# Will this change to a Trainium2 kernel pass its check?

The kernel runs 3 model parts in a row (retnet, t5enc, opt) on the 8 cores of one Trainium2 chip. It is written with Tile and Bass and kept as a source tree under src/, which a build step joins into one file. The check builds it, runs it in the instruction-level simulator with the race detector on, and compares the outputs with a reference. The source before the change passes.

## The change

~~~diff
--- a/src/retnet/layer.py
+++ b/src/retnet/layer.py
@@ -17,6 +17,7 @@
         env.stream.start()
         env.vectors.turn()
         self.angle_rows, self.angles, self.fade, self.res, self.turned = angle_rows, None, None, {}, {}
+        self.scaled = {}
         self.keys, self.values = [], []
     def place(self, c):
         return Place(c, c.index, c.index)
@@ -38,6 +39,7 @@
             start.append(tables.start_fade(env) if not start else None)
         extras = [lambda: residual_of(first), fade, lambda: residual_of(second), fade, lambda: env.consts.more(env)]
         yield from self.turn(second, BETWEEN, extras)
+        self.scaled_angles(second)
         for _ in env.vectors.groups[1:]:
             env.vectors.turn()
             yield BETWEEN
@@ -54,15 +56,20 @@
             if extras:
                 extras.pop(0)()
             yield wait
-        self.angles = self.angles or tables.angles(env, self.angle_rows)
-        cos, sin = tables.scaled_angles(env, self.angles[c], stats.along_rows(env, scale, c), c)
-        self.turned[c] = h, scale, cos, sin
+        self.turned[c] = h, scale
+    def scaled_angles(self, c):
+        if c not in self.scaled:
+            env = self.env
+            self.angles = self.angles or tables.angles(env, self.angle_rows)
+            along = stats.along_rows(env, self.turned[c][1], c)
+            self.scaled[c] = tables.scaled_angles(env, self.angles[c], along, c)
+        return self.scaled[c]
     def line(self, c, hand_over):
         env, place = self.env, self.place(c)
         yield lambda: len(self.keys) == c.index and c in self.turned
-        h, scale, cos, sin = self.turned[c]
+        h, scale = self.turned[c]
         env.before_send(56)
-        q, k, val, gate = yield from qkvg.run(env, h, scale, cos, sin, c)
+        q, k, val, gate = yield from qkvg.run(env, h, scale, lambda: self.scaled_angles(c), c)
         self.keys.append(k)
         self.values.append(val)
         env.before_send(12)
--- a/src/retnet/qkvg.py
+++ b/src/retnet/qkvg.py
@@ -3,7 +3,7 @@
 from src.common.linear import accumulate, tiles_by_token
 from src.common.weights import Rows
 from src.retnet import config
-def turned(env, name, area, h, cos, sin, chunk):
+def turned(env, name, area, h, angles, chunk):
     nc, n = env.nc, chunk.size
     yield from env.stream.wait([name])
     weight = env.stream.get(name)
@@ -13,6 +13,7 @@
         pairs = [(weight[:, k, first : config.DK : 2], h[:, k, :]) for k in range(KT)]
         accumulate(env, banks[-1][:, 0:n], pairs)
     even, odd = banks
+    cos, sin = angles()
     out = env.tile(f"{area}_{chunk.index}", [P, 2, n], BF)
     for i, (a, b, op) in enumerate(((even, odd, ALU.subtract), (odd, even, ALU.add))):
         left, right = env.tile("ret_turn", [P, n], F32), env.tile("ret_turn", [P, n], F32)
@@ -33,9 +34,9 @@
     yield from tiles_by_token(env, "lin", tokens, weight, config.DV, chunk.blocks, evacuate)
     env.stream.done(*weight.names)
     return out
-def run(env, h, scale, cos, sin, chunk):
-    q = yield from turned(env, "ret.q.0", "ret_q", h, cos, sin, chunk)
-    k = yield from turned(env, "ret.k.0", "ret_k", h, cos, sin, chunk)
+def run(env, h, scale, angles, chunk):
+    q = yield from turned(env, "ret.q.0", "ret_q", h, angles, chunk)
+    k = yield from turned(env, "ret.k.0", "ret_k", h, angles, chunk)
     val = yield from by_token(env, "ret.v", "ret_val", h, scale, ACT.Copy, chunk)
     gate = yield from by_token(env, "ret.g", "ret_gate", h, scale, ACT.Silu, chunk)
     return q, k, val, gate
~~~

## Review

The diff moves the angle scaling out of turn() in src/retnet/layer.py into a cached scaled_angles, called after turn(second) and inside qkvg.turned. In which order do turn and line run in src/retnet/layer.py?

~~~text
$ cat -n src/retnet/layer.py | sed -n '1,80p'
1	from src.common import output, project, residual, stats
2	from src.common.dims import J, P
3	from src.common.env import BF
4	from src.common.exchange import Place
5	from src.retnet import config, inputs, mlp, qkvg, retention, tables
6	BETWEEN = 4000
7	class Layer:
8	    def __init__(self, env):
9	        self.env = env
10	        first, second = config.CHUNKS
11	        env.vectors.load(env.nc.sync)
12	        self.rows = {first: inputs.load_blocks(env, first)}
13	        env.stream.start(2)
14	        angle_rows = tables.load_angles(env)
15	        env.stream.start(2)
16	        self.rows[second] = inputs.load_blocks(env, second)
17	        env.stream.start()
18	        env.vectors.turn()
19	        self.angle_rows, self.angles, self.fade, self.res, self.turned = angle_rows, None, None, {}, {}
20	        self.keys, self.values = [], []
21	    def place(self, c):
22	        return Place(c, c.index, c.index)
23	    def inputs(self):
24	        env = self.env
25	        env.before_send(0)
26	        first, second = config.CHUNKS
27	        yield from self.turn(first, 0, ())
28	        core = env.nc.gpsimd.partition_id()
29	        own = {c: inputs.load_own(env, c, core) for c in config.CHUNKS}
30	        for _ in env.vectors.groups[1:]:
31	            env.vectors.load(env.nc.gpsimd)
32	        yield 2 * BETWEEN
33	        def residual_of(c):
34	            self.res[c] = inputs.own_features(env, c, own[c])
35	        def fade(start=[]):
36	            if start:
37	                self.fade = tables.finish_fade(env, start[0])
38	            start.append(tables.start_fade(env) if not start else None)
39	        extras = [lambda: residual_of(first), fade, lambda: residual_of(second), fade, lambda: env.consts.more(env)]
40	        yield from self.turn(second, BETWEEN, extras)
41	        for _ in env.vectors.groups[1:]:
42	            env.vectors.turn()
43	            yield BETWEEN
44	    def turn(self, c, between, extras):
45	        env, extras = self.env, list(extras)
46	        h = env.exchange.feature_view(self.place(c))
47	        steps = inputs.turn(env, h, c, self.rows[c], between)
48	        while True:
49	            try:
50	                wait = next(steps)
51	            except StopIteration as end:
52	                scale = end.value
53	                break
54	            if extras:
55	                extras.pop(0)()
56	            yield wait
57	        self.angles = self.angles or tables.angles(env, self.angle_rows)
58	        cos, sin = tables.scaled_angles(env, self.angles[c], stats.along_rows(env, scale, c), c)
59	        self.turned[c] = h, scale, cos, sin
60	    def line(self, c, hand_over):
61	        env, place = self.env, self.place(c)
62	        yield lambda: len(self.keys) == c.index and c in self.turned
63	        h, scale, cos, sin = self.turned[c]
64	        env.before_send(56)
65	        q, k, val, gate = yield from qkvg.run(env, h, scale, cos, sin, c)
66	        self.keys.append(k)
67	        self.values.append(val)
68	        env.before_send(12)
69	        yield lambda: self.fade is not None and c in self.res
70	        mix = yield from retention.run(env, q, self.keys, self.values, gate, self.fade, c)
71	        res = self.res[c]
72	        arrivals = yield from project.partial(env, "ret.o", mix, 2, place, c)
73	        scale = yield from residual.add_and_send(env, place, arrivals, res, res, "ret.g_m", config.EPS, c)
74	        env.before_send(19)
75	        arrivals = yield from mlp.run(env, h, scale, place, c)
76	        out = env.tile(f"out_{c.index}", [P, J, c.size], BF)
77	        yield from residual.add(env, place, arrivals, res, out)
78	        hand_over(out)
79	        yield 20_000
80	        yield from output.deliver(env, out, c, 0, 20_000)
~~~

The diff calls angles() in src/retnet/qkvg.py after two banks are accumulated and before they are read. How are the two banks allocated there, and what reads them?

~~~text
$ cat -n src/retnet/qkvg.py | sed -n '1,45p'
1	from src.common.dims import KT, P
2	from src.common.env import ACT, ALU, BF, F32
3	from src.common.linear import accumulate, tiles_by_token
4	from src.common.weights import Rows
5	from src.retnet import config
6	def turned(env, name, area, h, cos, sin, chunk):
7	    nc, n = env.nc, chunk.size
8	    yield from env.stream.wait([name])
9	    weight = env.stream.get(name)
10	    banks = []
11	    for first in (0, 1):
12	        banks.append(env.bank("wide"))
13	        pairs = [(weight[:, k, first : config.DK : 2], h[:, k, :]) for k in range(KT)]
14	        accumulate(env, banks[-1][:, 0:n], pairs)
15	    even, odd = banks
16	    out = env.tile(f"{area}_{chunk.index}", [P, 2, n], BF)
17	    for i, (a, b, op) in enumerate(((even, odd, ALU.subtract), (odd, even, ALU.add))):
18	        left, right = env.tile("ret_turn", [P, n], F32), env.tile("ret_turn", [P, n], F32)
19	        nc.vector.tensor_tensor(left[:], a[:, 0:n], cos[:], ALU.mult)
20	        nc.vector.tensor_tensor(right[:], b[:, 0:n], sin[:], ALU.mult)
21	        nc.vector.tensor_tensor(out[:, i, :], left[:], right[:], op)
22	    env.stream.done(name)
23	    yield 0
24	    return out
25	def by_token(env, name, area, h, scale, func, chunk):
26	    weight = Rows(env.stream, name, KT, 8)
27	    out = env.tile(f"{area}_{chunk.index}", [P, len(chunk.blocks), config.DV], BF)
28	    def evacuate(i, block, bank):
29	        if func != ACT.Copy:
30	            env.other_table()
31	        env.nc.scalar.activation(out[:, i, :], bank, func, scale=scale[:, i : i + 1])
32	    tokens = lambda block: [h[:, k, block.here] for k in range(KT)]
33	    yield from tiles_by_token(env, "lin", tokens, weight, config.DV, chunk.blocks, evacuate)
34	    env.stream.done(*weight.names)
35	    return out
36	def run(env, h, scale, cos, sin, chunk):
37	    q = yield from turned(env, "ret.q.0", "ret_q", h, cos, sin, chunk)
38	    k = yield from turned(env, "ret.k.0", "ret_k", h, cos, sin, chunk)
39	    val = yield from by_token(env, "ret.v", "ret_val", h, scale, ACT.Copy, chunk)
40	    gate = yield from by_token(env, "ret.g", "ret_gate", h, scale, ACT.Silu, chunk)
41	    return q, k, val, gate
~~~

The diff calls stats.along_rows, tables.scaled_angles and tables.angles at a new moment. Where are these functions defined, and who else calls them in src?

~~~text
$ grep -rnE 'along_rows|scaled_angles|def angles|tables\.angles|angle_rows' src
src/retnet/layer.py:14:        angle_rows = tables.load_angles(env)
src/retnet/layer.py:19:        self.angle_rows, self.angles, self.fade, self.res, self.turned = angle_rows, None, None, {}, {}
src/retnet/layer.py:57:        self.angles = self.angles or tables.angles(env, self.angle_rows)
src/retnet/layer.py:58:        cos, sin = tables.scaled_angles(env, self.angles[c], stats.along_rows(env, scale, c), c)
src/retnet/tables.py:14:def angles(env, loaded):
src/retnet/tables.py:23:def scaled_angles(env, tables, along, chunk):
src/common/stats.py:5:def along_rows(env, column, chunk):
~~~

The lines of src/retnet/qkvg.py show turned allocates two banks of kind wide and reads them only after angles() in the change. The grep points to src/retnet/tables.py lines 14 and 23. Which banks and tiles do angles and scaled_angles take?

~~~text
$ cat -n src/retnet/tables.py | sed -n '1,60p'
1	from src.common.dims import P
2	from src.common.env import ACT, ALU, BF, F32
3	from src.common.evac import copy
4	from src.common.transpose import transpose_blocks
5	from src.retnet import config
6	from concourse import mybir
7	BLOCKS = config.TOKENS // P
8	def load_angles(env):
9	    out = []
10	    for name in ("retnet_cos", "retnet_sin"):
11	        out.append(env.tile("trig_rows", [P, BLOCKS, P], BF))
12	        env.nc.sync.dma_start(out=out[-1][:], in_=env.ins[name].rearrange("(b p) f -> p b f", p=P))
13	    return out
14	def angles(env, loaded):
15	    out = {c: [] for c in config.CHUNKS}
16	    for rows in loaded:
17	        for c in config.CHUNKS:
18	            turned = transpose_blocks(env, "wide", [rows[:, b.start // P, :] for b in c.blocks])
19	            tile = env.tile(f"ret_angles_{c.index}", [P, c.size], BF)
20	            copy(env, tile[:].rearrange("p (b q) -> p b q", q=P), turned)
21	            out[c].append(tile)
22	    return out
23	def scaled_angles(env, tables, along, chunk):
24	    out = []
25	    for name, table in zip(("ret_cos", "ret_sin"), tables):
26	        tile = env.tile(f"{name}_{chunk.index}", [P, chunk.size], F32)
27	        env.nc.vector.tensor_tensor(tile[:], table[:], along, ALU.mult)
28	        out.append(tile)
29	    return out
30	def start_fade(env):
31	    nc = env.nc
32	    decay = env.tile("ret_bn", [P, 1], BF)
33	    nc.gpsimd.dma_start(out=decay[:], in_=env.ins["retnet_log_decay"][0:1].partition_broadcast(P))
34	    decay32 = env.tile("ret_bn", [P, 1], F32)
35	    nc.vector.tensor_copy(decay32[:], decay[:])
36	    gap = env.tile("fade_gap", [P, config.TOKENS], mybir.dt.int32)
37	    nc.gpsimd.iota(gap[:], pattern=[[1, config.TOKENS]], base=0, channel_multiplier=-1)
38	    out = env.tile("ret_fade", [P, config.TOKENS], F32)
39	    nc.vector.tensor_scalar(out[:], gap[:], 0.0, None, ALU.max)
40	    env.exp_table()
41	    nc.scalar.activation(out[:], out[:], ACT.Exp, scale=decay32[:])
42	    return out
43	def finish_fade(env, out):
44	    nc = env.nc
45	    nc.vector.tensor_scalar(out[:], out[:], config.KEY_SCALE, None, ALU.mult)
46	    nc.gpsimd.affine_select(
47	        out[:], out[:], pattern=[[1, config.TOKENS]], compare_op=ALU.is_ge, fill=0.0, base=0, channel_multiplier=-1
48	    )
49	    return out
~~~

The grep points to src/common/stats.py line 5 for along_rows, called from the moved scaled_angles. Which bank does it take, and what does it read of the scale column?

~~~text
$ cat -n src/common/stats.py | sed -n '1,40p'
1	from src.common.dims import CORES, D, J, P
2	from src.common.env import ALU, BF, F32
3	from src.common.linear import accumulate
4	from src.common.roots import inverse_root
5	def along_rows(env, column, chunk):
6	    c, bank = env.consts, env.bank("small")
7	    for i, b in enumerate(chunk.blocks):
8	        diag = env.tile("diag", [P, P], F32)
9	        env.nc.vector.tensor_scalar(diag[:], c.ident32[:], column[:, i : i + 1], None, ALU.mult)
10	        env.matmul(bank[:, b.here], c.ones32[:], diag[:])
11	    return bank[:, 0 : chunk.size]
12	def sum_rows(env, tiles, chunk):
13	    env.exchange.claim(env.exchange.row_buffer())
14	    bank, row = env.bank("small"), env.tile("stat_row", [1, 1, chunk.size], F32)
15	    accumulate(env, bank[0:1, 0 : chunk.size], [(env.consts.ones[:, 0:1], tile) for tile in tiles])
16	    env.nc.vector.tensor_copy(row[:, 0, :], bank[0:1, 0 : chunk.size])
17	    return row
18	def total(env, every, chunk):
19	    bank = env.bank("small")
20	    env.matmul(bank[:, 0 : chunk.size], env.consts.ones32[0:CORES, :], every[:, 0, :])
21	    return bank[:, 0 : chunk.size]
22	def squares(env, x, chunk):
23	    square = env.tile(f"square_{chunk.index}", [P, J, chunk.size], BF)
24	    env.nc.vector.tensor_tensor(square[:], x, x, ALU.mult)
25	    return [square[:, j, :] for j in range(J)]
26	class Scale:
27	    def __init__(self, env, every, eps, chunk):
28	        self.env, self.every, self.eps, self.chunk = env, every, eps, chunk
29	        self.made = {}
30	    def inverse_root(self, out, source):
31	        inverse_root(self.env, out, source, 1.0 / D, self.eps)
32	    def with_tile(self):
33	        line = self.line()
34	        return self.made["line"], line
35	    def line(self):
36	        if "line" not in self.made:
37	            self.made["line"] = self.env.tile(f"scale_{self.chunk.index}", [P, self.chunk.size], F32)
38	            self.inverse_root(self.made["line"][:], total(self.env, self.every, self.chunk))
39	        return self.made["line"][:]
40	    def column(self, block, rows):
~~~

The banks of kind wide in src/retnet/qkvg.py line 12 stay unread across angles(). Where is bank defined, and who takes banks in src?

~~~text
$ grep -rnE '\.bank\(|def bank|"wide"|wide=|ret_turn|ret_cos|ret_sin' src
src/retnet/inputs.py:24:            turned = transpose_blocks(env, "wide", [rows[:, q * P : (q + 1) * P] for q in range(k, k + HALF)])
src/retnet/inputs.py:41:        turned = transpose_blocks(env, "wide", [rows[:, j * P : (j + 1) * P] for j in range(J)])
src/retnet/tables.py:18:            turned = transpose_blocks(env, "wide", [rows[:, b.start // P, :] for b in c.blocks])
src/retnet/tables.py:25:    for name, table in zip(("ret_cos", "ret_sin"), tables):
src/retnet/mlp.py:15:        bank, pre = env.bank("lin"), env.tile("ret_turn", [P, n], F32)
src/retnet/plan.py:7:            [(f"ret_angles_{c}", 768, 2), (f"ret_cos_{c}", 1536, 1), (f"ret_sin_{c}", 1536, 1)],
src/retnet/plan.py:24:    Shared([("ret_turn", 1536, 3)], [("x_junk", 4096, 1)], [("fade_gap", 3072, 1)]),
src/retnet/retention.py:16:        bank = env.bank("ret_scores")
src/retnet/retention.py:32:        bank = env.bank("ret_mix")
src/retnet/retention.py:43:        turned = transpose_blocks(env, "wide", [gated[:, e * P : (e + 1) * P] for e in range(config.KV_TILES)])
src/retnet/qkvg.py:12:        banks.append(env.bank("wide"))
src/retnet/qkvg.py:18:        left, right = env.tile("ret_turn", [P, n], F32), env.tile("ret_turn", [P, n], F32)
src/common/transpose.py:5:    bank = env.bank(area, [P, 1024], BF)
src/common/stats.py:6:    c, bank = env.consts, env.bank("small")
src/common/stats.py:14:    bank, row = env.bank("small"), env.tile("stat_row", [1, 1, chunk.size], F32)
src/common/stats.py:19:    bank = env.bank("small")
src/common/stats.py:47:            bank = env.bank("small")
src/common/output.py:79:        turned = transpose_blocks(env, "wide", [mine[:, j, b.here] for j in range(J)])
src/common/arena.py:22:    def bank(self, area, shape=(P, 512), dtype=mybir.dt.float32, name=None):
src/common/project.py:22:            banks = [env.bank("wide") for _ in range(AT_ONCE)]
src/common/project.py:36:    bank = env.bank("wide")
src/common/vectors.py:17:        turned = env.bank("small", [P, 1024], BF)
src/common/env.py:24:    def bank(self, area, shape=(128, 512), dtype=F32, name=None):
src/common/env.py:25:        return self.arena.bank(area, shape, dtype, name)
src/common/env.py:46:            bank = self.bank("lin")
src/common/linear.py:13:        bank = env.bank(area)
src/common/linear.py:21:        bank = env.bank(area)
src/common/attention.py:16:    bank, last = env.bank("lin"), plan.sees(chunk.blocks[-1])
src/layout.py:63:    "wide": (2, 1, 4),
src/opt/norm.py:49:        bank = self.env.bank("small")
src/opt/attention.py:10:    bank, known = env.bank("opt_scores"), min(made, n)
src/opt/qkv.py:33:        bank = env.bank("lin")[rows, 0 : config.QKV]
src/t5enc/mlp.py:18:        banks = [env.bank("lin") for _ in both]
src/t5enc/attention.py:11:    bank = env.bank("t5_scores", [P, len(keys), 512])
~~~

The lines show angles fills four transposes from kind wide, between the accumulation of even and odd and their reads, and the grep shows the wide entry at src/layout.py line 63. Which banks and slots do its three numbers give?

~~~text
$ cat -n src/layout.py | sed -n '20,95p'
20	    ("vectors_1", 256, 1),
21	    ("vectors_2", 256, 1),
22	    ("exact_0", 32, 1),
23	    ("exact_1", 128, 1),
24	    ("exact_2", 128, 1),
25	    ("eps", 32, 2),
26	    ("dev_rows_0", 768, 1),
27	    ("dev_rows_2", 768, 1),
28	    ("stat_rows_0", 1536, 1),
29	    ("stat_rows_1", 1536, 1),
30	    ("stat_rows_2", 1536, 1),
31	    ("stat_row", 1536, 2),
32	    ("square_0", 1536, 1),
33	    ("square_1", 1536, 1),
34	    ("column_0", 32, 1),
35	    ("column_1", 32, 1),
36	    ("top", 32, 16),
37	    ("diag", 512, 1),
38	    ("scale_0", 1536, 1),
39	    ("scale_1", 1536, 1),
40	    *((f"send_{c}_{j}", 384 if c == 2 else 768, 1) for c in range(3) for j in range(2)),
41	    ("rows_out_0", 1536, 1),
42	    ("rows_out_1", 1536, 1),
43	    ("out_0", 1536, 1),
44	    ("out_1", 1536, 1),
45	    ("res_0", 3072, 1),
46	    ("res_1", 3072, 1),
47	    ("h_0", 12416, 1),
48	    ("met_0", 12288, 1),
49	]
50	_PARTS = [("part_0", 6144, 1), ("part_1", 6144, 1)]
51	SBUF, _at = stack(0, *_COMMON)
52	_parts, _end = stack(_at, *_PARTS)
53	_early, _early_end = stack(_at, *retnet.EARLY)
54	assert _early_end <= _end
55	_layers = [stack(_end, *areas) for areas in (retnet.AREAS, t5enc.AREAS, opt.AREAS)]
56	assert _layers[2][1] <= stack(_end, *t5enc.BEFORE_OPT)[1]
57	_second, LOW = stack(max(end for _, end in _layers), ("h_1", 12416, 1), ("met_1", 12288, 1))
58	for _areas in (_parts, _early, _second, *(areas for areas, _ in _layers)):
59	    SBUF |= _areas
60	LOW_LATE = _layers[2][1]
61	BANKS = {
62	    "lin": (0, 1, 2),
63	    "wide": (2, 1, 4),
64	    "ret_scores": (2, 1, 2),
65	    "ret_mix": (4, 1, 2),
66	    "t5_scores": (2, 2, 2),
67	    "t5_turn": (6, 1, 2),
68	    "opt_scores": (2, 1, 3),
69	    "opt_turn": (5, 1, 2),
70	    "small": (7, 1, 1),
71	}
72	def add_loads(stream, ins, t5_done):
73	    loads = opt.loads(ins)
74	    stream.add(retnet.loads(ins) + t5enc.loads(ins) + loads[: opt.EARLY], LOW)
75	    for load in loads[opt.EARLY :]:
76	        load.when = t5_done
77	    stream.add(loads[opt.EARLY :], LOW_LATE)
78	def vectors(ins):
79	    (first, second), (third, last) = retnet.vectors(ins), opt.vectors(ins)
80	    return [first, second + t5enc.vectors(ins) + third, last]
~~~

The grep points to src/common/arena.py line 22 for bank. How are slots numbered, and what does a bank request do there?

~~~text
$ cat -n src/common/arena.py | sed -n '1,75p'
1	from concourse import mybir
2	from src.common.dims import BANK, P
3	class Area:
4	    def __init__(self, pool, base, slot, count):
5	        self.pool, self.base, self.slot, self.count, self.turn = pool, base, slot, count, 0
6	    def tile(self, shape, dtype, name):
7	        size = mybir.dt.size(dtype)
8	        for n in shape[1:]:
9	            size *= n
10	        assert size <= self.slot, (name, size, self.slot)
11	        at = self.base + self.turn % self.count * self.slot
12	        self.turn += 1
13	        return self.pool.tile(list(shape), dtype, name=name, offset=at)
14	class Arena:
15	    def __init__(self, tc, ctx, sbuf, banks):
16	        self.pool = pool = ctx.enter_context(tc.sbuf_pool(name="arena", bufs=1))
17	        psum = ctx.enter_context(tc.psum_pool(name="banks", bufs=1))
18	        self.sbuf = {k: Area(pool, *v) for k, v in sbuf.items()}
19	        self.banks = {k: Area(psum, first * BANK, width * BANK, n) for k, (first, width, n) in banks.items()}
20	    def tile(self, area, shape, dtype, name=None):
21	        return self.sbuf[area].tile(shape, dtype, name or area)
22	    def bank(self, area, shape=(P, 512), dtype=mybir.dt.float32, name=None):
23	        return self.banks[area].tile(shape, dtype, name or area)
24	class Shared:
25	    def __init__(self, *lists):
26	        self.lists = lists
27	def stack(base, *rows):
28	    out = {}
29	    for row in rows:
30	        if isinstance(row, Shared):
31	            stacks = [stack(base, *rows) for rows in row.lists]
32	            for areas, _ in stacks:
33	                out |= areas
34	            base = max(end for _, end in stacks)
35	            continue
36	        name, slot, count = row
37	        assert slot % 32 == 0, name
38	        out[name] = (base, slot, count)
39	        base += slot * count
40	    return out, base
~~~

The grep shows that ret_angles, ret_cos, ret_sin and ret_turn are placed in src/retnet/plan.py lines 7 and 24. What shares memory with them and with trig_rows, now that trig_rows is read later?

~~~text
$ cat -n src/retnet/plan.py | sed -n '1,60p'
1	from src.common.arena import Shared
2	from src.common.dims import KT
3	from src.common.weights import by_rows, rows
4	def _line(c, blocks):
5	    return [
6	        Shared(
7	            [(f"ret_angles_{c}", 768, 2), (f"ret_cos_{c}", 1536, 1), (f"ret_sin_{c}", 1536, 1)],
8	            [(f"ret_faded_{c}", blocks * 768, 1)],
9	            [(f"ret_mixT_{c}", 3072, 1)],
10	        ),
11	        (f"ret_q_{c}", 1536, 1),
12	        (f"ret_k_{c}", 1536, 1),
13	        (f"ret_val_{c}", 3072, 1),
14	        (f"ret_gate_{c}", 3072, 1),
15	        Shared([(f"ret_mix_{c}", 2048, 3)], [(f"ret_hid_{c}", 3072, 1)], [(f"ret_own_{c}", 1536, 1)]),
16	        (f"ret_cols_{c}", 32, 4),
17	    ]
18	AREAS = [
19	    *_line(0, 3),
20	    Shared(_line(1, 6), [("trig_rows", 1536, 2)]),
21	    ("ret_fade", 3072, 1),
22	    ("ret_gated", 1024, 2),
23	    ("ret_bn", 32, 4),
24	    Shared([("ret_turn", 1536, 3)], [("x_junk", 4096, 1)], [("fade_gap", 3072, 1)]),
25	]
26	EARLY = [("x_rows", 4096, 3)]
27	def loads(ins):
28	    w = {k.removeprefix("retnet_w_"): v for k, v in ins.items() if k.startswith("retnet_w_")}
29	    return (
30	        by_rows("ret.q", w["q"], KT)
31	        + by_rows("ret.k", w["k"], KT)
32	        + by_rows("ret.v", w["v"], 8)
33	        + by_rows("ret.g", w["g"], 8)
34	        + by_rows("ret.o", w["o"], 2)
35	        + by_rows("ret.up", w["up"], 8)
36	        + by_rows("ret.down", w["down"], 2)
37	    )
38	def vectors(ins):
39	    return [(["ret.g_a"], rows(ins["retnet_g_a"]))], [(["ret.g_m"], rows(ins["retnet_g_m"]))]
~~~

src/layout.py line 63 and src/common/arena.py line 11 place wide at banks 2 to 5 with four slots in rotation, so even and odd plus four transposes from tables.angles make six requests. Which generator driver orders inputs against line, deciding whether angles is first built inside qkvg.turned?

~~~text
$ grep -rnE '\.inputs\(|\.line\(|next\(|heap|def (wait|before_send|run|drive)|residual_of|CHUNKS =|HALF =' src
src/retnet/config.py:3:CHUNKS = chunks(TOKENS, 384)
src/retnet/layer.py:33:        def residual_of(c):
src/retnet/layer.py:39:        extras = [lambda: residual_of(first), fade, lambda: residual_of(second), fade, lambda: env.consts.more(env)]
src/retnet/layer.py:50:                wait = next(steps)
src/retnet/inputs.py:9:HALF = KT // 2
src/retnet/mlp.py:8:def run(env, h, scale, place, chunk):
src/retnet/mlp.py:20:            nc.vector.tensor_tensor(pre[:], bank[:, 0:n], scale.line(), ALU.mult)
src/retnet/retention.py:25:def run(env, q, keys, values, gate, fade, chunk):
src/retnet/qkvg.py:36:def run(env, h, scale, cos, sin, chunk):
src/schedule.py:7:def run(env):
src/schedule.py:16:    one = [line(first, c, (0, c), None, lambda l, _, give, c=c: l.line(c, give)) for c in CHUNKS]
src/schedule.py:17:    two = [line(second, c, (1, c), (0, c), lambda l, x, give, c=c: l.line(c, x, give)) for c in CHUNKS]
src/schedule.py:19:    three = [line(third, c, None, start, lambda l, x, _, c=c: l.line(c, x)) for c in OPT_CHUNKS]
src/schedule.py:21:    lines = [("inputs", first.inputs()), *named("opt", three), *named("retnet", one), *named("t5enc", two)]
src/common/stats.py:33:        line = self.line()
src/common/section.py:9:    def next(self):
src/common/section.py:13:        env, nc, (pe, act, dve) = self.env, self.env.nc, self.next()
src/common/section.py:30:        env, nc, (pe, act, dve) = self.env, self.env.nc, self.next()
src/common/section.py:40:        env, nc, (pe, act, dve) = self.env, self.env.nc, self.next()
src/common/output.py:83:        i = next(i for i, b in enumerate(blocks) if b.start <= start < b.stop)
src/common/stream.py:56:        return self.env.now >= self.next_time() and self.begin_next()
src/common/stream.py:67:    def begin_next(self):
src/common/stream.py:76:        return self.begin_next()
src/common/stream.py:78:        at = next(i for i, load in enumerate(self.waiting) if load.name == name)
src/common/stream.py:105:    def wait(self, names):
src/common/weave.py:21:    def run(self, lines):
src/common/weave.py:32:            wait = next(entry.line)
src/common/env.py:35:    def before_send(self, microseconds):
src/common/attention.py:18:        first = next(b for b in chunk.blocks if plan.sees(b) > r)
src/common/attention.py:28:def run(env, plan, chunk, finish):
src/opt/config.py:3:CHUNKS = chunks(TOKENS, 192)
src/opt/mlp.py:8:def run(env, layer, h, folded, scale, sums, place, chunk):
src/opt/mlp.py:19:        nc.vector.tensor_tensor(pre[:], bank[:, 0:n], scale.line(), ALU.mult)
src/opt/attention.py:17:def run(env, folded, mask, q, keys, values, chunk):
src/opt/qkv.py:9:def run(env, layer, h, folded, scale, keys, values, chunk):
src/opt/qkv.py:21:            nc.vector.tensor_tensor(pre[:], bank[:, 0:n], scale.line(), ALU.mult)
src/t5enc/config.py:3:CHUNKS = chunks(TOKENS, 384)
src/t5enc/mlp.py:8:def run(env, h, scale, place, chunk):
src/t5enc/mlp.py:25:                nc.vector.tensor_tensor(pre[:], bank[:, 0:n], scale.line(), ALU.mult)
src/t5enc/attention.py:18:def run(env, bias, q, keys, values, chunk):
(43 lines in all)
~~~

src/common/arena.py line 13 hands each tile an explicit offset and line 12 only turns a counter. What does the Tile library do when a tile overlaps one that is used later?

~~~text
$ grep -rnE '(overlap|releas|deadlock|cycle|overwrit).*(tile|slot|pool|offset)|(tile|slot|pool|offset).*(overlap|releas|deadlock|overwrit)' docs
(library or docs, not printed)
~~~

The documentation grep pointed to 02-tile.md lines 48 and 246: overlapping hand-placed tiles still get waits, and a release depends on each accessor. The src grep showed src/schedule.py line 21 naming inputs beside the lines, and src/common/weave.py line 32 advancing them. How does weave choose which generator to advance?

~~~text
$ cat -n src/common/weave.py | sed -n '1,60p'
1	from dataclasses import dataclass
2	from typing import Any
3	SLACK = 1500
4	class Soon(float):
5	    pass
6	class Arrival(float):
7	    pass
8	class SoonArrival(Soon, Arrival):
9	    pass
10	@dataclass
11	class Line:
12	    name: str
13	    line: Any
14	    wait: Any = 0.0
15	    soon: bool = False
16	    slack: float = 0.0
17	    left: float = 0.0
18	class Weaver:
19	    def __init__(self, env, side):
20	        self.env, self.side = env, side
21	    def run(self, lines):
22	        lines = [Line(name, line) for name, line in lines]
23	        while lines:
24	            entry = self.choose(lines)
25	            if not self.step(entry):
26	                lines.remove(entry)
27	            self.side.pace()
28	    def step(self, entry):
29	        env, before = self.env, self.env.now
30	        env.line = entry
31	        try:
32	            wait = next(entry.line)
33	        except StopIteration:
34	            return False
35	        entry.left -= env.now - before
36	        entry.wait = wait if callable(wait) else env.now + wait
37	        entry.soon, entry.slack = isinstance(wait, Soon), SLACK * isinstance(wait, Arrival)
38	        return True
39	    def choose(self, lines):
40	        env, timed = self.env, []
41	        while not timed:
42	            for entry in lines:
43	                if callable(entry.wait) and entry.wait():
44	                    entry.wait = env.now
45	            timed = [e for e in lines if not callable(e.wait)]
46	            if not timed and not self.side.hurry():
47	                raise RuntimeError(f"stuck: {[(e.name, e.wait.__qualname__) for e in lines]}")
48	        first = min(e.wait for e in timed)
49	        while (time := self.side.next_time()) < first:
50	            if time > env.now:
51	                env.keep_warm(time - env.now)
52	                env.now = time
53	            if not self.side.pace():
54	                break
55	        if first > env.now:
56	            env.keep_warm(first - env.now)
57	            env.now = first
58	        ready = [e for e in timed if e.wait <= env.now]
59	        ready = [e for e in ready if e.wait + e.slack <= env.now] or ready
60	        return min(ready, key=lambda e: (not e.soon, e.left))
~~~

The lines show weave advances ready generators by wait, slack, soon and left; the moment ret.q.0 becomes available was not shown, so the order stays weighed as likely. Hazards: wide bank reuse by tables.angles, the single small bank, trig_rows against ret_angles_1 and ret_cos_1, and line ordering. Do the six wide requests make a cycle?

## Verdict

1. The change moves tables.angles and scaled_angles out of Layer.turn. For the first chunk they now run at the call angles() in qkvg.turned, after both wide banks are filled and before VectorE reads them.
2. Before, layer.py lines 57-62 built the angles before the line could take its banks.
3. tables.py lines 16-18 make four transposes (two tables, two chunks), and transpose.py line 5 takes a bank for each. layout.py line 63 gives wide four slots, banks 2-5; arena.py line 11 rotates them without a check. Even and odd plus four is six, so the third transpose lands on even and the fourth on odd. Both are read afterwards, at qkvg.py lines 19-20.
4. Tile makes a first write on old bytes wait for the old tile's users. The third transpose would wait for the multiply of even, which needs cos, scaled from the table; the sin multiply needs the table copied from that same transpose. This is a cycle.
5. It needs line 0 to reach angles() before turn(second) ends. layer.py lines 32 and 40 delay inputs by 8000 and by further steps of 4000; the arrival of ret.q.0 was not read. Open, likely fires.
6. The small bank is read at once by scaled_angles, tables.py line 27. The wait in layer.py line 62 keeps line 1 behind turned[1]; later lifetimes of trig_rows against its region were not fully traced. Open, lighter.

Forecast: deadlock.

## The check

~~~text
tile_stack_retnet_t5enc_opt.py: 49 modules, 1957 lines
E   concourse.bass_interp.DeadlockException: Deadlock detected!
E   Tile ret_o_1_733 (needed by I-19341, InstRemoteWaitInc from src/common/stream.py:97) is waiting for a slot of tag 'offset=151008 bytes=8192 bufs=1 align_bytes=32' of pool 'arena' (bufs=1); all of that tag's slots are held by ret_q_0_139.
E   Tile wide_343 (needed by I-344, InstMatmult from src/common/env.py:51) is waiting for a slot of tag 'offset=8192 bytes=2048 bufs=1 align_bytes=32' of pool 'banks' (bufs=1); all of that tag's slots are held by wide_297.
E   If the tiles on a line above must be live at the same time, raise bufs= for their tag or give some of them another tag.
E   If tiles on the same bytes must be live at the same time, give one of them other bytes, for example with offset= or a larger ring window.
Core 0 deadlocked waiting for tile slot ret_o_1_733 (space=SB, bytes=1048576, tag=Some("offset=151008 bytes=8192 bufs=1 align_bytes=32_arena_95")) in I-19341
Core 0 deadlocked waiting for tile slot wide_343 (space=PSUM, bytes=262144, tag=Some("offset=8192 bytes=2048 bufs=1 align_bytes=32_banks_98")) in I-344
(cores stuck: [0]; every core's waits and its program are in check.log)
1 failed
~~~

## Finding the cause

The check confirms a cycle of tile slots: wide_343 waits for bytes 8192, held by wide_297. Which instructions in check.log name these two tiles, and from which source lines?

~~~text
$ grep -rnE 'wide_(297|343)|wide_2[0-9][0-9]\b|wide_3[0-4][0-9]\b' check.log
89406:Core 0 deadlocked waiting for tile slot wide_343 (space=PSUM, bytes=262144, tag=Some("offset=8192 bytes=2048 bufs=1 align_bytes=32_banks_98")) in instruction I-344
118457:E   Tile wide_343 (needed by I-344, InstMatmult from src/common/env.py:51) is waiting for a slot of tag 'offset=8192 bytes=2048 bufs=1 align_bytes=32' of pool 'banks' (bufs=1); all of that tag's slots are held by wide_297.
~~~

The bank counts rest on one request for each transpose_blocks call, called at src/retnet/tables.py line 18. Does src/common/transpose.py take exactly one bank for each call?

~~~text
$ cat -n src/common/transpose.py | sed -n '1,20p'
1	from src.common.dims import P
2	from src.common.env import BF
3	def transpose_blocks(env, area, blocks):
4	    n, (p, f) = len(blocks), blocks[0].shape
5	    bank = env.bank(area, [P, 1024], BF)
6	    out = bank[0:f, 0 : n * p].rearrange("f (n p) -> f n p", p=p)
7	    for i, block in enumerate(blocks):
8	        env.transpose(out[:, i, :], block, env.consts.ident[0:p, 0:p])
9	    return out
~~~

src/retnet/inputs.py line 24 takes wide banks too. Where does inputs.turn yield, since that decides whether line 0 reaches qkvg.turned during turn(second)?

~~~text
$ cat -n src/retnet/inputs.py | sed -n '1,50p'
1	from concourse import bass
2	from src.common.costs import EVACUATE
3	from src.common.dims import D, FS, J, KT, P
4	from src.common.env import ACT, ALU, BF, F32
5	from src.common.evac import copy
6	from src.common.roots import inverse_root
7	from src.common.transpose import transpose_blocks
8	from src.retnet import config
9	HALF = KT // 2
10	def load_blocks(env, chunk):
11	    x, out = env.ins["retnet_x"], []
12	    for b in chunk.blocks:
13	        rows = env.tile("x_rows", [P, x.shape[1]], BF)
14	        env.nc.sync.dma_start(out=rows[:], in_=x[b.start : b.stop, :])
15	        out.append(rows)
16	    return out
17	def turn(env, every, chunk, blocks, between):
18	    nc = env.nc
19	    squares = env.tile(f"ret_cols_{chunk.index}", [P, len(blocks)], F32)
20	    for i, (b, rows) in enumerate(zip(chunk.blocks, blocks)):
21	        junk = env.tile("x_junk", [P, rows.shape[1]], BF)
22	        nc.scalar.activation(junk[:], rows[:], ACT.Square, accum_out=squares[:, i : i + 1])
23	        for k in (0, HALF):
24	            turned = transpose_blocks(env, "wide", [rows[:, q * P : (q + 1) * P] for q in range(k, k + HALF)])
25	            gain = env.vectors.columns("ret.g_a", k, HALF).unsqueeze(2).broadcast_to([P, HALF, P])
26	            nc.vector.tensor_tensor(every[:, k : k + HALF, b.here], turned, gain, ALU.mult)
27	            yield between
28	    scale = env.tile(f"ret_cols_{chunk.index}", [P, len(blocks)], F32)
29	    inverse_root(env, scale[:], squares[:], 1.0 / D, config.EPS)
30	    yield EVACUATE
31	    return scale
32	def load_own(env, chunk, core):
33	    rows = env.tile(f"ret_own_{chunk.index}", [P, len(chunk.blocks), FS], BF)
34	    x = env.ins["retnet_x"][chunk.start : chunk.stop, bass.ds(core * FS, FS)]
35	    env.nc.gpsimd.dma_start(out=rows[:], in_=x.rearrange("(b p) f -> p b f", p=P))
36	    return rows
37	def own_features(env, chunk, own):
38	    out = env.tile(f"res_{chunk.index}", [P, J, chunk.size], F32)
39	    for i, b in enumerate(chunk.blocks):
40	        rows = own[:, i, :]
41	        turned = transpose_blocks(env, "wide", [rows[:, j * P : (j + 1) * P] for j in range(J)])
42	        copy(env, out[:, :, b.here], turned)
43	    return out
~~~

transpose_blocks takes one bank for each call, and inputs.turn yields after each half block at line 27. A cure could send the angle transposes to kind lin. Does src/common/linear.py keep a lin bank live across a yield?

~~~text
$ cat -n src/common/linear.py | sed -n '1,45p'
1	from src.common.dims import J, KT
2	ARRIVAL = sorted(range(KT), key=lambda k: k % J)
3	def by_arrival(pairs):
4	    return [pairs[k] for k in ARRIVAL] if len(pairs) == KT else pairs
5	def accumulate(env, out, pairs):
6	    last = len(pairs) - 1
7	    for i, (lhsT, rhs) in enumerate(pairs):
8	        end = env.matmul(out, lhsT, rhs, i == 0, i == last)
9	    return end
10	def tiles_by_feature(env, area, weight, moving, tiles, width, evacuate):
11	    for m in tiles:
12	        yield from env.stream.wait(weight.pieces(m))
13	        bank = env.bank(area)
14	        accumulate(env, bank[:, 0:width], by_arrival(list(zip(weight.columns(m), moving, strict=True))))
15	        evacuate(m, bank[:, 0:width])
16	        weight.leave(m)
17	        yield 0
18	def tiles_by_token(env, area, tokens, weight, width, blocks, evacuate):
19	    yield from env.stream.wait(weight.names)
20	    for i, block in enumerate(blocks):
21	        bank = env.bank(area)
22	        out = bank[0 : block.size, 0:width]
23	        accumulate(env, out, by_arrival(list(zip(tokens(block), weight.rows(), strict=True))))
24	        evacuate(i, block, out)
25	        yield 0
~~~

The earlier grep showed src/common/env.py line 46 taking a lin bank too, and the message names line 51 for the matmul. Does that bank outlive its method, and what does a transpose call?

~~~text
$ cat -n src/common/env.py | sed -n '20,85p'
20	        self.act_table = None
21	        self.line = None
22	    def tile(self, area, shape, dtype=BF, name=None):
23	        return self.arena.tile(area, shape, dtype, name)
24	    def bank(self, area, shape=(128, 512), dtype=F32, name=None):
25	        return self.arena.bank(area, shape, dtype, name)
26	    def either(self):
27	        self.turn += 1
28	        return self.turn % 2 == 0
29	    def exp_table(self):
30	        if self.act_table != LN_EXP:
31	            self.act_table = LN_EXP
32	            self.nc.scalar.preload_act_table_set(LN_EXP)
33	    def other_table(self):
34	        self.act_table = None
35	    def before_send(self, microseconds):
36	        self.line.left = microseconds * 1e3
37	    def matmul(self, out, lhsT, rhs, start=True, stop=True):
38	        passes = 4 if rhs.dtype == F32 else 1
39	        self.now += max(PE_FLOOR, rhs.free_size() * passes * PE_COLUMN)
40	        made = self.nc.tensor.matmul(out, lhsT=lhsT, rhs=rhs, start=start, stop=stop)
41	        self.last = made.ins.name
42	        return made
43	    def keep_warm(self, idle):
44	        count = int((idle * WARM_PART - WARM_SPARE) / (WARM * PE_COLUMN))
45	        if count > 0:
46	            bank = self.bank("lin")
47	        for _ in range(count):
48	            self.nc.tensor.matmul(bank[:, 0:WARM], lhsT=self.consts.zeros[:, 0:128], rhs=self.consts.zeros[:], start=True, stop=True)
49	    def transpose(self, out, block, identity):
50	        self.now += PE_FLOOR
51	        self.last = self.nc.tensor.transpose(out, block, identity).ins.name
~~~

check.log shows I-344 as a PE transpose of trig_rows_151 into wide_343, with a no-sync dependency on I-340. What instructions does check.log list from line 99340 on?

~~~text
$ cat -n check.log | sed -n '99340,99375p'
99340	I-76: ACT Drain wait:S[barrier_Pool_Activation_PE_DVE_SP_release]==0  update:S[barrier_Pool_Activation_PE_DVE_SP_gather]++1
99341	I-77: ACT EventSemaphore wait:S[barrier_Pool_Activation_PE_DVE_SP_release]>=1  update:S[barrier_Pool_Activation_PE_DVE_SP_release]--1
99342	I-78:  PE Drain wait:S[barrier_Pool_Activation_PE_DVE_SP_release]==0  update:S[barrier_Pool_Activation_PE_DVE_SP_gather]++1
99343	I-79:  PE EventSemaphore wait:S[barrier_Pool_Activation_PE_DVE_SP_release]>=1  update:S[barrier_Pool_Activation_PE_DVE_SP_release]--1
99344	I-80: DVE Drain wait:S[barrier_Pool_Activation_PE_DVE_SP_release]==0  update:S[barrier_Pool_Activation_PE_DVE_SP_gather]++1
99345	I-81: DVE EventSemaphore wait:S[barrier_Pool_Activation_PE_DVE_SP_release]>=1  update:S[barrier_Pool_Activation_PE_DVE_SP_release]--1
99346	I-82:  SP Drain wait:S[barrier_Pool_Activation_PE_DVE_SP_release]==0  update:S[barrier_Pool_Activation_PE_DVE_SP_gather]++1
99347	I-83:  SP EventSemaphore wait:S[barrier_Pool_Activation_PE_DVE_SP_release]>=1  update:S[barrier_Pool_Activation_PE_DVE_SP_release]--1
99348	I-84:  PL Drain 
99349	I-85:  PL EventSemaphore wait:S[barrier_Pool_Activation_PE_DVE_SP_gather]>=4  update:S[barrier_Pool_Activation_PE_DVE_SP_gather]-=4
99350	I-86:  PL EventSemaphore  update:S[barrier_Pool_Activation_PE_DVE_SP_release]+=4
99351	I-89:  PL br target=tile_context_88_test_tile_stack_retnet_t5enc_opt  layer=timed_kernel
99352	I-90: ACT br target=tile_context_88_test_tile_stack_retnet_t5enc_opt  layer=timed_kernel
99353	I-91:  PE br target=tile_context_88_test_tile_stack_retnet_t5enc_opt  layer=timed_kernel
99354	I-92: DVE br target=tile_context_88_test_tile_stack_retnet_t5enc_opt  layer=timed_kernel
99355	I-93:  SP br target=tile_context_88_test_tile_stack_retnet_t5enc_opt  layer=timed_kernel
99356	tile_context_88_test_tile_stack_retnet_t5enc_opt:
99361	critical_140_load_inner:
99362	I-142:  SP DMACopy out=[sym_ap(ret_q_0_139)] in=[sym_ap(retnet_w_q)] queue=qSPDynamicHW mode=Copy oob_is_err=True cce_op=AluOpType.bypass single_packet=False dst_dge_shape=(262144, 4, 512, 16, 1048576, 32, 0, 1) ant_dge_precooked=False  update:S[load_0]+=16 layer=timed_kernel
99363	I-19310:  SP br no_sync_deps=[I-142] target=critical_140_load_end  layer=timed_kernel
99364	critical_145_load_inner:
99365	I-147:  SP DMACopy out=[sym_ap(ret_k_0_144)] in=[sym_ap(retnet_w_k)] queue=qSPDynamicHW mode=Copy oob_is_err=True cce_op=AluOpType.bypass single_packet=False dst_dge_shape=(262144, 4, 512, 16, 1048576, 32, 0, 1) ant_dge_precooked=False  update:S[load_1]+=16 layer=timed_kernel
99366	I-19315:  SP br no_sync_deps=[I-147] target=critical_145_load_end  layer=timed_kernel
99367	critical_154_load_inner:
99368	I-156:  SP DMACopy out=[sym_ap(ret_v_0_153)] in=[sym_ap(retnet_w_v)] queue=qSPDynamicHW mode=Copy oob_is_err=True cce_op=AluOpType.bypass single_packet=False ant_dge_precooked=True  update:S[load_2]+=16 layer=timed_kernel
[cut]
~~~

The message gives no reader of wide_297. Which instructions in check.log name trig_rows, ret_cos_0, ret_sin_0 or ret_angles_0?

~~~text
$ grep -rnE 'sym_ap\((trig_rows|ret_cos_0|ret_sin_0|ret_angles_0)_[0-9]+' check.log
(not printed)
~~~

The log shows I-344, a transpose of trig_rows_151, waiting for wide_297 at bytes 8192; linear.py lines 13-15 and 21-24 fill and evacuate lin banks before yielding. Does moving the angle transposes to kind lin remove the cycle?

The message names wide_343, needed by I-344 from env.py line 51, a transpose, and waiting for bytes 8192, held by wide_297. turn(first) takes six wide banks (three blocks, two halves, inputs.py lines 20-24). With four slots from bank 2, the next request lands on slot 6 mod 4 = 2, bank 4, 4 x 2048 = 8192 bytes. That is even in qkvg.turned; odd takes bank 5. The change then calls angles() before both are read. tables.angles takes banks 2, 3, 4 and 5 for its four transposes. The third wants even's bank, whose release needs the multiplies by cos and sin; sin needs that third transpose. Each waits for the other. Calling angles() after the accumulation set it off.

~~~diff
--- a/src/retnet/tables.py
+++ b/src/retnet/tables.py
@@ -15,7 +15,7 @@
     out = {c: [] for c in config.CHUNKS}
     for rows in loaded:
         for c in config.CHUNKS:
-            turned = transpose_blocks(env, "wide", [rows[:, b.start // P, :] for b in c.blocks])
+            turned = transpose_blocks(env, "lin", [rows[:, b.start // P, :] for b in c.blocks])
             tile = env.tile(f"ret_angles_{c.index}", [P, c.size], BF)
             copy(env, tile[:].rearrange("p (b q) -> p b q", q=P), turned)
             out[c].append(tile)
~~~

The build likely succeeds and the check likely passes: the angle transposes rotate over banks 0 and 1, each copied out before its bank is asked for again, while even and odd keep banks 4 and 5. The scaling still follows the first accumulation.

~~~text
tile_stack_retnet_t5enc_opt.py: 49 modules, 1957 lines
Relative error of output 0 in the simulator: 4.507e-03
Relative error of output 1 in the simulator: 6.092e-03
Relative error of output 2 in the simulator: 7.601e-03
1 passed
~~~

## Why

In the changed kernel, qkvg.turned filled two wide banks, even and odd, and called angles() before reading them. There tables.angles took one wide bank for each of four transposes, while src/layout.py gives wide four slots. The third transpose, into wide_343, waited for the slot at bytes 8192, held by wide_297, which the bank counts identify as even. The multiplies that read even came later and needed cos and sin, and sin is scaled from the table that this transpose begins. The scheduler refused the build. With only the area of those transposes changed to lin, the check passed. The pattern: six requests on four wide slots, with the first two still unread, failed; reading even and odd with no wide request in between held, before the change and in the version that passed.

Read before the verdict: src/retnet/layer.py:1-80, src/retnet/qkvg.py:1-45, src/retnet/tables.py:1-60, src/common/stats.py:1-40, src/layout.py:20-95, src/common/arena.py:1-75, src/retnet/plan.py:1-60, src/common/weave.py:1-60.
